# Will this change to a Trainium2 kernel pass its check?

The kernel runs 3 model parts in a row (internlm, longf, tinymoe) on the 8 cores of one Trainium2 chip. It is written with Tile and Bass and kept as a source tree under src/, which a build step joins into one file. The check builds it, runs it in the instruction-level simulator with the race detector on, and compares the outputs with a reference. The source before the change passes.

## The change

~~~diff
--- a/src/common/arena.py
+++ b/src/common/arena.py
@@ -9,16 +9,16 @@
 C = B + 38912
 LAST = C + 3 * PIECE
 assert LAST + 1152 <= 229344
-SLOTS = [A, B, A + PIECE, A + 2 * PIECE, R1 + 1664, R1 + 13952, C, B + PIECE, B + 2 * PIECE, R1 + 26240, C + PIECE, C + 2 * PIECE]
+SLOTS = [A, B, A + PIECE, A + 2 * PIECE, R1 + 1664, R1 + 13952, C, B + PIECE, B + 2 * PIECE, C + PIECE, C + 2 * PIECE, R1 + 26240]
 BANKS = {
     0: "x transposed (chunks 0..7); scores of units 6, 7 and 8; scores of longf units 12, 15; longf output, down and the sum of its parts; expert sum",
-    1: "x transposed (chunks 8..15); q/k transposed of tiles 3, 4; scores of unit 8; weights of unit 9; internlm output, the rest and tile 0; longf down; expert sum",
-    2: "q/k/v, even tiles; scores of unit 9; longf k of tile 0; weights of odd longf units; longf up; expert sum",
-    3: "q/k/v, odd tiles; scores of unit 9; longf q/v of tile 0; mix of odd longf units; longf up; gate, even",
-    4: "q/k transposed of tiles 0..2, weights of a unit transposed; x1 transposed; norms; up, even",
-    5: "scores, even units; internlm output for longf; longf k of tile 1; longf up; gate, odd; added slices",
-    6: "scores, odd units; internlm output for longf; longf q/v of tile 1; y0 turned back; longf down; up, odd",
-    7: "gates of the expert layer; mix of a unit; y0 of tile 0 turned back; longf down; rows of the expert layer (5 and 6 too); expert sum",
+    1: "x transposed (chunks 8..15); q/k transposed of tile 4; scores of unit 8; weights of unit 9; internlm output, the last tile for longf, tile 0 and the rest; longf down; expert sum",
+    2: "q/k/v, even tiles; scores of unit 9; longf k of the second tile; weights of odd longf units; longf up; y0 turned back; expert sum",
+    3: "q/k/v, odd tiles; internlm output for longf; scores of unit 9; longf q/v of the second tile; mix of odd longf units; longf up; y0 of tile 0 turned back; gate, even",
+    4: "q/k transposed of tiles 0..3, weights of a unit transposed; x1 transposed; norms; up, even",
+    5: "scores, even units; internlm output for longf; longf k of the first tile; longf up; gate, odd; added slices",
+    6: "scores, odd units; internlm output for longf; longf q/v of the first tile; longf down; up, odd",
+    7: "mix of a unit; gates of the expert layer; longf down; rows of the expert layer (5 and 6 too); expert sum",
 }
 class Places:
     def __init__(self, tensors):
--- a/src/internlm/deliver.py
+++ b/src/internlm/deliver.py
@@ -6,17 +6,18 @@
 def pe(k):
     pe, t, s = k.nc.tensor, k.t, k.s
     pe.wait_ge(s.yp, 2)
-    for n, (bank, rows, parts) in enumerate(((6, 128, [t.yT[:, j, b] for j in range(OWN) for b in range(BLOCKS)]), (7, FIRST, [t.yT0[:, b] for b in range(BLOCKS)]))):
+    pe.wait_ge(s.ge, 3)
+    for n, (bank, rows, parts) in enumerate(((2, 128, [t.yT[:, j, b] for j in range(OWN) for b in range(BLOCKS)]), (3, FIRST, [t.yT0[:, b] for b in range(BLOCKS)]))):
         for m, part in enumerate(parts):
             last = pe.transpose(k.bank16[bank][0:rows, 128 * m : 128 * m + 128], part, t.ident)
         last.then_inc(s.nt, 1)
 def act(k):
     a, t, s = k.nc.scalar, k.t, k.s
     a.wait_ge(s.nt, 1)
-    a.copy(t.yn.rearrange("t j n -> t (j n)"), k.bank16[6]).then_inc(s.nv, 1)
+    a.copy(t.yn.rearrange("t j n -> t (j n)"), k.bank16[2]).then_inc(s.nv, 1)
     a.wait_ge(s.x2s, X_OUT)
     a.wait_ge(s.nt, 2)
-    a.copy(t.yn0, k.bank16[7][0:FIRST, 0 : 128 * BLOCKS]).then_inc(s.nv, 1)
+    a.copy(t.yn0, k.bank16[3][0:FIRST, 0 : 128 * BLOCKS]).then_inc(s.nv, 1)
 def pool(k, ranks):
     g, t, s = k.nc.gpsimd, k.t, k.s
     for arm in g.switch_core_id(n=IDS):
--- a/src/longf/mlp.py
+++ b/src/longf/mlp.py
@@ -50,10 +50,11 @@
     if q == 0:
         if tile == 0:
             pe.wait_ge(s.xf, 1)
-            pe.wait_ge(s.ys, 2)
+            pe.wait_ge(s.ys, 3)
             k.stream.wait(pe, "bdown", "wd")
         else:
-            pe.wait_ge(s.nv, 2)
+            pe.wait_ge(s.me, FIRST_UNIT + UNITS)
+            pe.wait_ge(s.ex, FIRST_UNIT + UNITS)
         for lo, hi in parts:
             pe.matmul(y[:, lo:hi], t.quarter[32:33, :], t.rows[32:33, lo:hi], start=True, stop=False, skip_group_check=True)
     pe.wait_ge(s.ge, q + 1)
--- a/src/order/experts.py
+++ b/src/order/experts.py
@@ -6,7 +6,7 @@
     plan.load_pieces(k, 7, 15)
 def pe(k):
     enter.spread_pe(k)
-    warm.pe(k, 2, 2)
+    warm.pe(k, 2, 1)
     for e in range(5):
         experts.pe(k, "gate", e)
         experts.pe(k, "up", e)
--- a/src/order/longf.py
+++ b/src/order/longf.py
@@ -25,44 +25,38 @@
 def pe(k):
     for u in (10, 11, 12):
         attend.scores_pe(k, u)
+    first.first_pe(k, 0, 1)
     attend.turn_pe(k, 10)
-    first.first_pe(k, 0, 1)
+    attend.scores_pe(k, 13)
     attend.turn_pe(k, 11)
     attend.mix_pe(k, 10)
+    attend.scores_pe(k, 14)
     first.first_pe(k, 1, 2)
     attend.turn_pe(k, 12)
     attend.mix_pe(k, 11)
-    first.first_pe(k, 2, 4)
+    attend.scores_pe(k, 15)
+    first.first_pe(k, 2, 3)
+    attend.turn_pe(k, 13)
     attend.mix_pe(k, 12)
-    for u in (13, 14, 15):
-        attend.scores_pe(k, u)
-    first.rest_begin_pe(k, False)
-    first.rest_pe(k, False, 2, 0, 4)
-    attend.turn_pe(k, 13)
-    first.rest_pe(k, False, 2, 4, 8)
+    first.first_pe(k, 3, 4)
     attend.turn_pe(k, 14)
     attend.mix_pe(k, 13)
-    first.rest_pe(k, False, 3, 0, 4)
     attend.turn_pe(k, 15)
     attend.mix_pe(k, 14)
-    first.rest_pe(k, False, 3, 4, 8)
     attend.mix_pe(k, 15)
 def act(k):
-    for step, u in zip("xxtxttxxtxtt", (10, 11, 10, 12, 11, 12, 13, 14, 13, 15, 14, 15)):
+    for step, u in zip("xxtxtxtxtxtt", (10, 11, 10, 12, 11, 13, 12, 14, 13, 15, 14, 15)):
         (attend.exp_act if step == "x" else attend.turned_act)(k, u)
 def dve(k):
     steps = {"m": attend.max_dve, "w": attend.weigh, "o": attend.mixed_dve}
-    for step, u in zip("mmwmwowoo", (10, 11, 10, 12, 11, 10, 12, 11, 12)):
+    for step, u in zip("mmwmwomwomwomwowoo", (10, 11, 10, 12, 11, 10, 13, 12, 11, 14, 13, 12, 15, 14, 13, 15, 14, 15)):
         steps[step](k, u)
     first.first_dve(k)
-    for step, u in zip("mmwmwowoo", (13, 14, 13, 15, 14, 13, 15, 14, 15)):
-        steps[step](k, u)
-    first.rest_dve(k, False)
     gates.diagonal_dve(k)
 def pool(k):
     for arm in k.nc.gpsimd.switch_core_id(n=IDS):
+        scatter.send(k, arm)
         gather.first_part(k, arm)
-        scatter.send(k, arm)
         gather.rest_part(k, arm)
 PROGRAMS = (sp, pool, pe, act, dve)
 
--- a/src/order/mlp.py
+++ b/src/order/mlp.py
@@ -14,18 +14,18 @@
     mplan.load_pieces(k, 6, 7)
     enter.sent_sp(k, (0, 1, 2))
 def pe(k):
+    output.begin_pe(k)
+    first.rest_begin_pe(k, False)
+    for b in (2, 3):
+        first.rest_pe(k, False, b, 0, 8)
+    gates.pe(k)
+    output.pe(k)
     first.rest_begin_pe(k, True)
-    first.rest_pe(k, True, 2, 0, 8)
-    gates.pe(k)
-    output.begin_pe(k)
-    first.rest_pe(k, True, 3, 0, 4)
-    output.pe(k)
-    first.rest_pe(k, True, 3, 4, 8)
     output.pair_pe(k)
-    warm.pe(k, 2, 5)
+    first.rest_pe(k, True, 2, 0, 4)
     mlp.turn_pe(k)
-    warm.pe(k, 4, 5)
-    deliver.pe(k)
+    first.rest_pe(k, True, 2, 4, 8)
+    first.rest_pe(k, True, 3, 0, 8)
     for q in range(3):
         mlp.up_pe(k, q)
     for tile in range(2):
@@ -40,12 +40,11 @@
         enter.pick_pe(k)
         enter.pair_pe(k)
         enter.spread_scale_pe(k)
-        warm.pe(k, 15, 5)
-    enter.idle_pe(k, 16, 5)
+    deliver.pe(k)
+    warm.pe(k, 8, 5)
 def act(k):
     output.act(k)
     k.nc.scalar.preload_act_table_set("gelu_apprx_tanh_and_others")
-    deliver.act(k)
     for q in range(3):
         mlp.gelu_act(k, q)
     k.nc.scalar.preload_act_table_set("natural_log_exp_and_others")
@@ -55,11 +54,13 @@
     for _ in enter.owners(k.nc.scalar):
         enter.squares_act(k)
         enter.rms_act(k)
+    deliver.act(k)
 def dve(k):
+    first.rest_dve(k, False)
     gates.dve(k)
     output.dve(k)
+    mlp.turned_dve(k)
     first.rest_dve(k, True)
-    mlp.turned_dve(k)
     output.rest_dve(k)
     for tile in range(2):
         parts.copy(k, tile, k.nc.vector)
@@ -70,11 +71,10 @@
         enter.scaled_dve(k)
 def pool(k):
     mlp.share_pool(k)
-    first.add_pool(k)
-    deliver.pool(k, range(4, 8))
     parts.pool(k, 0)
     parts.pool(k, 1)
+    first.add_pool(k)
     enter.pool(k)
-    deliver.pool(k, range(4))
+    deliver.pool(k, range(8))
 PROGRAMS = (sp, pool, pe, act, dve)
 
--- a/src/tinymoe/experts.py
+++ b/src/tinymoe/experts.py
@@ -7,7 +7,7 @@
     pe, t, s, j = k.nc.tensor, k.t, k.s, PIECES.index((kind, e))
     if j == 0:
         pe.wait_ge(s.hs, SOURCES)
-        pe.wait_ge(s.ge, 3)
+        pe.wait_ge(s.nv, 2)
     if e >= 2:
         pe.wait_ge(s.sl if kind == "gate" else s.hd, e - 1)
     w, acc = getattr(t, f"piece{j}"), rows(k, kind, e)
--- a/src/tinymoe/plan.py
+++ b/src/tinymoe/plan.py
@@ -24,7 +24,7 @@
     zone_a = [(s.tx, 2 * TILES), (s.sq, there(TILES - 1)), (s.acc, TILES)]
     units = [(s.pv, UNITS)]
     sends = [(s.nt, 2), (s.x1s, MIX_OUT), (s.x1ps, PART_OUT), (s.x2s, X_OUT)]
-    return [[(s.tx, 6), (s.sq, 9)], [], zone_a, zone_a, units, units, [(s.lo, 1)], [(s.oo, 3)], [(s.oo, 3)], sends, [(s.up, 3)], [(s.dn, 2), (s.yp, 2)]][j]
+    return [[(s.tx, 6), (s.sq, 9)], [], zone_a, zone_a, units, units, [(s.lo, 1)], [(s.oo, 3)], [(s.oo, 3)], [(s.up, 3)], [(s.dn, 2), (s.yp, 2)], sends][j]
 def small(k):
     parts = [(k.t.gt, k.ins["tinymoe_gates"][:]), (k.t.gm, k.ins["tinymoe_g_m"].rearrange("(p c) -> p c", c=CHUNKS))]
     return [(*k.stream.book(name, 1), *part) for name, part in zip(("gates", "gm"), parts)]
~~~

## Review

Nothing has been printed yet besides the change itself, which reorders the programs, moves banks and permutes SLOTS. Which files make up the source tree under src, so the files behind the changed names can be found?

~~~text
$ wc -l src/*
    1 src/NAME
  206 src/build.py
   33 src/common/arena.py
   42 src/common/consts.py
   27 src/common/exchange.py
   28 src/common/layernorm.py
    5 src/common/matmul.py
    6 src/common/root.py
   22 src/common/routes.py
   63 src/common/softmax.py
   30 src/common/stream.py
    6 src/common/types.py
    9 src/common/warm.py
   44 src/internlm/attend.py
   25 src/internlm/config.py
   47 src/internlm/deliver.py
   27 src/internlm/gather.py
   23 src/internlm/heads.py
   29 src/internlm/norm.py
   72 src/internlm/output.py
   56 src/internlm/plan.py
   45 src/internlm/project.py
   23 src/internlm/turn.py
   38 src/longf/attend.py
   17 src/longf/config.py
   35 src/longf/finish.py
   27 src/longf/handover.py
   64 src/longf/mlp.py
   42 src/longf/output.py
   33 src/longf/parts.py
   44 src/longf/plan.py
   41 src/longf/project.py
   12 src/longf/scatter.py
   48 src/main.py
  271 src/order/attention.py
   36 src/order/experts.py
   67 src/order/longf.py
   79 src/order/mlp.py
   10 src/schedule.py
   12 src/tinymoe/config.py
   29 src/tinymoe/down.py
   76 src/tinymoe/enter.py
   38 src/tinymoe/experts.py
   21 src/tinymoe/gates.py
   49 src/tinymoe/plan.py
   51 src/tinymoe/reduce.py
 2009 total
~~~

The listing shows 46 files, with the changed orders in src/order/longf.py and src/order/mlp.py and the bank table in src/common/arena.py. Which banks, semaphores and waits do the functions of src/internlm/output.py use?

~~~text
$ cat -n src/internlm/output.py | sed -n '1,72p'
1	from src.common.matmul import accumulate
2	from src.common.types import ALU
3	from src.internlm.config import BLOCKS, FIRST, HEAD_CHUNKS, MIX_IN, OWN, PART_IN, TILE0, UNITS, block
4	def chunks(k, slot, b, tokens=slice(0, 128)):
5	    t = k.t
6	    return [(block(t.wo[:, c], b), t.mixT[:, slot, c // 2, c % 2, tokens]) for c in range(HEAD_CHUNKS)]
7	def next_pe(k, slot, bank, free):
8	    pe, t, s, own = k.nc.tensor, k.t, k.s, slot < OWN
9	    for sem, value in free:
10	        pe.wait_ge(sem, value)
11	    pe.wait_ge(getattr(s, f"x1t{slot}"), MIX_IN)
12	    for b in range(2):
13	        out = k.bank[bank][:, 128 * b : 128 * b + 128]
14	        if own:
15	            pe.matmul(out, block(t.xo[:, slot], b), t.ident, start=b == 0, stop=False, skip_group_check=True)
16	        last = accumulate(pe, out, chunks(k, slot, b), new=b == 0 and not own, done=not own)
17	    if not own:
18	        last.then_inc(s.pp, 1)
19	def add_pe(k, j, bank):
20	    k.nc.tensor.wait_ge(getattr(k.s, f"x1p{j}"), PART_IN)
21	    part = k.t.pr[:, j, 0:2].rearrange("p b t -> p (b t)")
22	    k.nc.tensor.matmul(k.bank[bank][:, 0:256], k.t.ident, part, start=False, stop=True, skip_group_check=True).then_inc(k.s.ob, 1)
23	def part_dve(k, j, bank):
24	    k.nc.vector.wait_ge(k.s.pp, j + 1)
25	    k.nc.vector.tensor_copy(k.t.pf[:, j, 0:2].rearrange("p b t -> p (b t)"), k.bank[bank][:, 0:256]).then_inc(k.s.pc, 1)
26	def next_dve(k, j, bank):
27	    k.nc.vector.wait_ge(k.s.ob, j + 1)
28	    k.nc.vector.tensor_copy(k.t.yT[:, j, 0:2].rearrange("p b t -> p (b t)"), k.bank[bank][:, 0:256]).then_inc(k.s.yb0, 1)
29	def first_pe(k, lo, hi):
30	    pe, t, s, y = k.nc.tensor, k.t, k.s, k.bank[1].rearrange("p (b t) -> p b t", b=BLOCKS)
31	    if lo == 0:
32	        pe.wait_ge(getattr(s, f"x1t{TILE0}"), MIX_IN)
33	        for sem, value in ((s.te, UNITS), (s.pc, 2), (s.yb0, 2)):
34	            pe.wait_ge(sem, value)
35	    for b in range(lo, hi):
36	        last = accumulate(pe, y[:, b], chunks(k, TILE0, b), new=b == 0, done=False)
37	        last = pe.matmul(y[:, b, 0:FIRST], block(t.xo0, b), t.ident[0:FIRST, 0:FIRST], start=False, stop=b == BLOCKS - 1, skip_group_check=True)
38	    if hi == BLOCKS:
39	        last.then_inc(s.oo, 1)
40	def rest_block(k, b):
41	    return k.bank[1][:, 256 * (b - 2) : 256 * (b - 1)]
42	def rest_begin_pe(k, own):
43	    pe, t, s = k.nc.tensor, k.t, k.s
44	    pe.wait_ge(s.ys, 2 if own else 1)
45	    for b in (2, 3) if own else ():
46	        for j in range(OWN):
47	            out = rest_block(k, b)[:, 128 * j : 128 * j + 128]
48	            pe.matmul(out, block(t.xo[:, j], b), t.ident, start=b == 2 and j == 0, stop=False, skip_group_check=True)
49	def rest_pe(k, own, b, first, end):
50	    t, tiles = k.t, slice(0, OWN) if own else slice(OWN, 2 * OWN)
51	    pairs = ((block(t.wo[:, c], b), t.mixT[:, tiles, c // 2, c % 2]) for c in range(first, end))
52	    new = not own and b == 2 and first == 0
53	    last = accumulate(k.nc.tensor, rest_block(k, b), pairs, new=new, done=end == HEAD_CHUNKS)
54	    if b == BLOCKS - 1 and end == HEAD_CHUNKS:
55	        last.then_inc(k.s.oo, 1)
56	def first_dve(k):
57	    dve, t, y = k.nc.vector, k.t, k.bank[1].rearrange("p (b t) -> p b t", b=BLOCKS)
58	    dve.wait_ge(k.s.oo, 1)
59	    dve.tensor_copy(t.pf0, y[:, :, FIRST:128])
60	    dve.tensor_copy(t.own0, y[:, :, 0:FIRST]).then_inc(k.s.ys, 1)
61	def rest_dve(k, own):
62	    dve, t, rest = k.nc.vector, k.t, k.bank[1].rearrange("p (b j t) -> p j b t", b=2, j=OWN)
63	    dve.wait_ge(k.s.oo, 3 if own else 2)
64	    dve.tensor_copy(t.own if own else t.pf[:, :, 2:4], rest).then_inc(k.s.ys, 1)
65	def add_pool(k):
66	    g, t, s = k.nc.gpsimd, k.t, k.s
67	    g.wait_ge(s.x1p2, PART_IN)
68	    g.wait_ge(s.ys, 1)
69	    g.tensor_tensor(t.yT0, t.own0, t.pr0, ALU.add).then_inc(s.yp, 1)
70	    g.wait_ge(s.x1p3, PART_IN)
71	    g.wait_ge(s.ys, 3)
72	    g.tensor_tensor(t.yT[:, :, 2:4], t.own, t.pr[:, :, 2:4], ALU.add).then_inc(s.yp, 1)
~~~

output.py lines 43 to 55 put the rest products into bank 1 behind ys, and lines 56 to 72 hand on ys and yp. In src/longf/mlp.py, which banks do turn_pe, up_pe and down_pe use, and behind which waits?

~~~text
$ cat -n src/longf/mlp.py | sed -n '1,64p'
1	from src.common.exchange import send_all
2	from src.common.matmul import accumulate
3	from src.common.routes import IDS, order, rank
4	from src.common.types import ACT
5	from src.longf.config import CHUNKS, FIRST_UNIT, HALF, HIDDEN, MATES, UNITS, X1_IN
6	ROWS = (2, 3, 5)
7	def turn_pe(k):
8	    pe, s = k.nc.tensor, k.s
9	    pe.wait_ge(s.te, FIRST_UNIT + UNITS)
10	    pe.wait_ge(s.xb, 1)
11	    for c in range(3):
12	        last = pe.transpose(k.bank16[4][:, 128 * c : 128 * c + 128], k.t.x1b[:, 128 * c : 128 * c + 128], k.t.ident)
13	    last.then_inc(s.xt, 1)
14	def turned_dve(k):
15	    k.nc.vector.wait_ge(k.s.xt, 1)
16	    k.nc.vector.tensor_copy(k.t.x1T.rearrange("p c h t -> p (c h t)"), k.bank16[4][:, 0:HALF]).then_inc(k.s.xv, 1)
17	def share_pool(k):
18	    g, t, s = k.nc.gpsimd, k.t, k.s
19	    for arm in g.switch_core_id(n=IDS):
20	        g.wait_ge(s.xv, 1)
21	        me = rank(arm)
22	        own = (t.xg[:, me % MATES].rearrange("p c h t -> p (c h t)"), t.x1T.rearrange("p c h t -> p (c h t)"), 0)
23	        send_all(g, arm, {peer: [own] for peer in order(me)[::2]}, s.x4r, s.x4s)
24	def out_sp(k):
25	    k.nc.sync.wait_ge(k.s.xv, 1)
26	def up_pe(k, q):
27	    pe, t, s, acc = k.nc.tensor, k.t, k.s, k.bank[ROWS[q]]
28	    if q == 0:
29	        k.stream.wait(pe, "bup", "wu")
30	        pe.wait_ge(s.me, FIRST_UNIT + UNITS)
31	    for f in range(2):
32	        lo = 128 * (2 * q + f)
33	        ones = t.ones[0:1, :].unsqueeze(1).to_broadcast([1, 2, 128])
34	        pe.matmul(acc[:, 256 * f : 256 * f + 256], t.rows[0:1, lo : lo + 128], ones, start=f == 0, stop=False, skip_group_check=True)
35	    if q == 0:
36	        pe.wait_ge(s.x4r, X1_IN)
37	    for f in range(2):
38	        lo = 128 * (2 * q + f)
39	        pairs = ((t.wu[:, c, lo : lo + 128], t.xg[:, :, c % 3, c // 3]) for c in range(CHUNKS))
40	        last = accumulate(pe, acc[:, 256 * f : 256 * f + 256], pairs, new=False)
41	    last.then_inc(s.up, 1)
42	def gelu_act(k, q):
43	    k.nc.scalar.wait_ge(k.s.up, q + 1)
44	    k.nc.scalar.activation(k.t.hid[:, 2 * q : 2 * q + 2].rearrange("p f t -> p (f t)"), k.bank[ROWS[q]], ACT.Gelu_apprx_tanh).then_inc(k.s.ge, 1)
45	def output_of(k, tile):
46	    return k.every[:, 6 * tile : 6 * tile + 2].rearrange("p b n -> p (b n)")[:, 0:768]
47	def down_pe(k, tile, q):
48	    pe, t, s, y = k.nc.tensor, k.t, k.s, output_of(k, tile)
49	    parts = ((0, 512), (512, 768))
50	    if q == 0:
51	        if tile == 0:
52	            pe.wait_ge(s.xf, 1)
53	            pe.wait_ge(s.ys, 2)
54	            k.stream.wait(pe, "bdown", "wd")
55	        else:
56	            pe.wait_ge(s.nv, 2)
57	        for lo, hi in parts:
58	            pe.matmul(y[:, lo:hi], t.quarter[32:33, :], t.rows[32:33, lo:hi], start=True, stop=False, skip_group_check=True)
59	    pe.wait_ge(s.ge, q + 1)
60	    for f in (2 * q, 2 * q + 1):
61	        for lo, hi in parts:
62	            last = pe.matmul(y[:, lo:hi], t.hid[:, f, 128 * tile : 128 * tile + 128], t.wd[:, f, lo:hi], start=False, stop=f == HIDDEN - 1, skip_group_check=True)
63	    if q == 2:
64	        last.then_inc(s.dn, 1)
~~~

In mlp.py up uses banks 2, 3, 5 behind me (line 30), and line 46 gives down tile 1 banks 6 and 7. In the new order of mlp.py gates.pe stands after the rest False products, and the new table keeps its bank 7. Which bank does src/tinymoe/gates.py write, and who reads it behind which waits?

~~~text
$ cat -n src/tinymoe/gates.py | sed -n '1,21p'
1	from src.common.types import ALU
2	from src.longf.config import FIRST_UNIT, UNITS
3	from src.tinymoe.config import EXPERTS, TOKENS
4	def diagonal_dve(k):
5	    dve, t, gp = k.nc.vector, k.t, k.s.gp
6	    k.stream.wait(dve, "gates")
7	    dve.wait_ge(k.s.idl, 16)
8	    dve.tensor_copy(t.gtf, t.gt).then_inc(gp, 1)
9	    dve.wait_ge(gp, 1)
10	    for e in range(EXPERTS):
11	        last = dve.tensor_scalar(t.diag[:, e], t.ident[0:TOKENS, 0:TOKENS], t.gtf[:, e : e + 1], None, ALU.mult)
12	    last.then_inc(gp, 1)
13	def pe(k):
14	    pe, t, s = k.nc.tensor, k.t, k.s
15	    pe.wait_ge(s.gp, 2)
16	    pe.wait_ge(s.me, FIRST_UNIT + UNITS)
17	    pe.matmul(k.bank[7][:, 0 : EXPERTS * TOKENS], t.ones[0:TOKENS, :], t.diag.rearrange("t e u -> t (e u)"), start=True, stop=True).then_inc(s.gq, 1)
18	def dve(k):
19	    dve, t, s = k.nc.vector, k.t, k.s
20	    dve.wait_ge(s.gq, 1)
21	    dve.tensor_copy(t.gb.rearrange("p e t -> p (e t)"), k.bank[7][:, 0 : EXPERTS * TOKENS]).then_inc(s.gp, 1)
~~~

gates.py line 17 is bank 7 behind me and read at line 21. In src/internlm/gather.py, what do first_part and rest_part wait on and send, now that scatter.send comes first?

~~~text
$ cat -n src/internlm/gather.py | sed -n '1,27p'
1	from src.common.exchange import send_all
2	from src.common.routes import order, rank
3	from src.internlm.config import FIRST, GROUP, MATES, ORDER, TILE0, slot_of
4	def tile(k, arm, i):
5	    g, t, s, me = k.nc.gpsimd, k.t, k.s, rank(arm)
6	    g.wait_ge(s.me, GROUP * (ORDER.index(i) + 1))
7	    die, m = divmod(me, MATES)
8	    slot = slot_of(die, i)
9	    to, mine = t.mixT[:, slot, m], t.mine[:, i].rearrange("e (h t) -> e h t", h=GROUP)
10	    if slot == TILE0:
11	        part = lambda a, h, n: a[:, h, FIRST * n : FIRST * n + FIRST]
12	        parts = [(part(to, h, n), part(mine, h, n0), 0) for h in range(GROUP) for n, n0 in enumerate((die, 1 - die))]
13	    else:
14	        parts = [(to.rearrange("e h t -> e (h t)"), t.mine[:, i], 0)]
15	    send_all(g, arm, {peer: parts for peer in order(me)[::2]}, getattr(s, f"x1t{slot}"), s.x1s, rows=4 * len(parts))
16	def part(k, arm, j):
17	    k.nc.gpsimd.wait_ge(k.s.pc, j + 1)
18	    flat = lambda a: a[:, j, 0:2].rearrange("p b t -> p (b t)")
19	    send_all(k.nc.gpsimd, arm, {rank(arm) ^ MATES: [(flat(k.t.pr), flat(k.t.pf), 0)]}, getattr(k.s, f"x1p{j}"), k.s.x1ps)
20	def first_part(k, arm):
21	    k.nc.gpsimd.wait_ge(k.s.ys, 1)
22	    flat = lambda a: a.rearrange("p b t -> p (b t)")
23	    send_all(k.nc.gpsimd, arm, {rank(arm) ^ MATES: [(flat(k.t.pr0), flat(k.t.pf0), 0)]}, k.s.x1p2, k.s.x1ps)
24	def rest_part(k, arm):
25	    k.nc.gpsimd.wait_ge(k.s.ys, 2)
26	    moves = [(k.t.pr[:, j, 2:4].rearrange("p b t -> p (b t)"), k.t.pf[:, j, 2:4].rearrange("p b t -> p (b t)"), 0) for j in range(2)]
27	    send_all(k.nc.gpsimd, arm, {rank(arm) ^ MATES: moves}, k.s.x1p3, k.s.x1ps)
~~~

The lines show that first_part waits on ys. Still open is the longf attention side that shares banks with the moved PE work. In src/longf/attend.py, which banks and waits do scores, turn, mix, exp and weigh use?

~~~text
$ cat -n src/longf/attend.py | sed -n '1,38p'
1	from src.common import softmax
2	from src.common.consts import RANKED
3	from src.longf.config import FIRST_UNIT, HALO, HEADS
4	def where(u):
5	    t, h = divmod(u - FIRST_UNIT, HEADS)
6	    return t, h, 256 + 128 * t
7	def scores_bank(k, u):
8	    return k.bank[(5, 6, 0)[(u - FIRST_UNIT) % 3]]
9	def scores_pe(k, u):
10	    t, h, n = where(u)
11	    if u == FIRST_UNIT:
12	        free = [(k.s.ld, 2), (k.s.la, 2), (k.s.con, RANKED)]
13	    else:
14	        free = {1: [], 2: [(k.s.ex, FIRST_UNIT)]}.get(u - FIRST_UNIT, [(k.s.ex, u - 2)])
15	    if u == FIRST_UNIT + HEADS:
16	        free = [*free, (k.s.x2h, HALO)]
17	    rows, b = slice(64 * (h % 2), 64 * (h % 2) + 64), h // 2
18	    masks = [(k.t.near, 128)] if t == 0 else [(k.t.far, 0), (k.t.near, 256)]
19	    softmax.scores_pe(k, u, scores_bank(k, u), [(k.t.q[rows, b, 128 * t : 128 * t + 128], k.t.kk[rows, b, 0:n], 0)], masks, free)
20	def max_dve(k, u):
21	    softmax.max_dve(k, u, scores_bank(k, u), where(u)[2])
22	def exp_act(k, u):
23	    softmax.exp_act(k, u, scores_bank(k, u), where(u)[2])
24	def weigh(k, u):
25	    softmax.weigh(k, u, where(u)[2])
26	def turn_pe(k, u):
27	    softmax.turn_pe(k, u, where(u)[2], k.bank16[4 - 2 * (u % 2)], [(k.s.te, u - 1)])
28	def turned_act(k, u):
29	    softmax.turned(k, u, where(u)[2], k.bank16[4 - 2 * (u % 2)], k.nc.scalar)
30	def mix_bank(k, u):
31	    return k.bank[7 - 4 * (u % 2)][0:64, 0:128]
32	def mix_pe(k, u):
33	    t, h, n = where(u)
34	    free = [(k.s.me, max(u - 1, FIRST_UNIT))]
35	    softmax.mix_pe(k, u, mix_bank(k, u), [k.t.vv[:, j, 64 * h : 64 * h + 64] for j in range(n // 128)], free)
36	def mixed_dve(k, u):
37	    t, h, n = where(u)
38	    softmax.mixed(k, u, mix_bank(k, u), k.t.lmix[:, h, 128 * t : 128 * t + 128], k.nc.vector)
~~~

Still open are the common softmax steps that the longf units call. Which waits and rotating buffers does src/common/softmax.py set for each step?

~~~text
$ cat -n src/common/softmax.py | sed -n '1,63p'
1	from src.common.matmul import accumulate
2	from src.common.types import ACT, ALU, X
3	SECOND = 10
4	POOLED = (0, 3)
5	def ring(k, name, u, n):
6	    return getattr(k.t, name if u < SECOND else name + "2")[:, u % 2, 0:n]
7	def counted(u):
8	    return sum((v in POOLED) == (u in POOLED) for v in range(u + 1))
9	def weighed(k, engine, u):
10	    engine.wait_ge(k.s.nw if u in POOLED else k.s.nm, counted(u))
11	def scores_pe(k, u, s, parts, masks, free):
12	    pe = k.nc.tensor
13	    for sem, value in free:
14	        pe.wait_ge(sem, value)
15	    todo = [(a, b, lo, True) for a, b, lo in parts] + [(k.t.ident, m, lo, False) for m, lo in masks]
16	    for n, (a, b, lo, new) in enumerate(todo):
17	        last = pe.matmul(s[:, lo : lo + b.shape[-1]], a, b, start=new, stop=n == len(todo) - 1, skip_group_check=True)
18	    last.then_inc(k.s.sc, 1)
19	def max_dve(k, u, s, n):
20	    k.nc.vector.wait_ge(k.s.sc, u + 1)
21	    k.nc.vector.tensor_reduce(k.t.stat[:, u, 0:1], s[:, 0:n], X, ALU.max, negate=True).then_inc(k.s.mx, 1)
22	def exp_act(k, u, s, n):
23	    act = k.nc.scalar
24	    if u >= 2:
25	        weighed(k, act, u - 2)
26	    act.wait_ge(k.s.mx, u + 1)
27	    act.activation(ring(k, "p", u, n), s[:, 0:n], ACT.Exp, bias=k.t.stat[:, u, 0:1], accum_out=k.t.stat[:, u, 1:2]).then_inc(k.s.ex, 1)
28	def reciprocal_dve(k, u):
29	    k.nc.vector.wait_ge(k.s.ex, u + 1)
30	    k.nc.vector.reciprocal(k.t.stat[:, u, 2:3], k.t.stat[:, u, 1:2]).then_inc(k.s.rc, 1)
31	def weigh(k, u, n):
32	    engine, nm = (k.nc.gpsimd, k.s.nw) if u in POOLED else (k.nc.vector, k.s.nm)
33	    if u not in POOLED:
34	        reciprocal_dve(k, u)
35	    if u >= 2:
36	        engine.wait_ge(k.s.pt, u - 1)
37	    engine.wait_ge(k.s.rc, u + 1)
38	    engine.tensor_scalar(ring(k, "pn", u, n), ring(k, "p", u, n), k.t.stat[:, u, 2:3], None, ALU.mult).then_inc(nm, 1)
39	def turn_pe(k, u, n, bank, free):
40	    pe = k.nc.tensor
41	    for sem, value in free:
42	        pe.wait_ge(sem, value)
43	    weighed(k, pe, u)
44	    for lo in range(0, n, 128):
45	        last = pe.transpose(bank[:, lo : lo + 128], ring(k, "pn", u, n)[:, lo : lo + 128], k.t.ident)
46	    last.then_inc(k.s.pt, 1)
47	def turned(k, u, n, bank, engine):
48	    if u >= 2:
49	        engine.wait_ge(k.s.pv, u - 1)
50	    engine.wait_ge(k.s.pt, u + 1)
51	    copy = engine.tensor_copy if engine is k.nc.vector else engine.copy
52	    copy(ring(k, "pT", u, n), bank[:, 0:n]).then_inc(k.s.te, 1)
53	def mix_pe(k, u, mix, values, free):
54	    pe = k.nc.tensor
55	    for sem, value in free:
56	        pe.wait_ge(sem, value)
57	    pe.wait_ge(k.s.te, u + 1)
58	    weights = ring(k, "pT", u, 128 * len(values))
59	    accumulate(pe, mix, ((v, weights[:, 128 * j : 128 * j + 128]) for j, v in enumerate(values))).then_inc(k.s.pv, 1)
60	def mixed(k, u, mix, dst, engine):
61	    engine.wait_ge(k.s.pv, u + 1)
62	    copy = engine.tensor_copy if engine is k.nc.vector else engine.copy
63	    copy(dst, mix).then_inc(k.s.me, 1)
~~~

The lines show that scores use banks 5, 6, 0, turns 4 and 2, mixes 7 and 3. Where does src/common/arena.py place the tiles, and who shares R1, A, B and C with the permuted SLOTS?

~~~text
$ cat -n src/common/arena.py | sed -n '1,33p'
1	from src.common.types import BF, F32
2	CONST = 16512
3	R1 = CONST + 3136
4	R2 = R1 + 43904
5	R4 = R2 + 41504
6	A = R4 + 10336
7	PIECE = 12288
8	B = A + 3 * PIECE
9	C = B + 38912
10	LAST = C + 3 * PIECE
11	assert LAST + 1152 <= 229344
12	SLOTS = [A, B, A + PIECE, A + 2 * PIECE, R1 + 1664, R1 + 13952, C, B + PIECE, B + 2 * PIECE, R1 + 26240, C + PIECE, C + 2 * PIECE]
13	BANKS = {
14	    0: "x transposed (chunks 0..7); scores of units 6, 7 and 8; scores of longf units 12, 15; longf output, down and the sum of its parts; expert sum",
15	    1: "x transposed (chunks 8..15); q/k transposed of tiles 3, 4; scores of unit 8; weights of unit 9; internlm output, the rest and tile 0; longf down; expert sum",
16	    2: "q/k/v, even tiles; scores of unit 9; longf k of tile 0; weights of odd longf units; longf up; expert sum",
17	    3: "q/k/v, odd tiles; scores of unit 9; longf q/v of tile 0; mix of odd longf units; longf up; gate, even",
18	    4: "q/k transposed of tiles 0..2, weights of a unit transposed; x1 transposed; norms; up, even",
19	    5: "scores, even units; internlm output for longf; longf k of tile 1; longf up; gate, odd; added slices",
20	    6: "scores, odd units; internlm output for longf; longf q/v of tile 1; y0 turned back; longf down; up, odd",
21	    7: "gates of the expert layer; mix of a unit; y0 of tile 0 turned back; longf down; rows of the expert layer (5 and 6 too); expert sum",
22	}
23	class Places:
24	    def __init__(self, tensors):
25	        self.tensors, self.used = tensors, set()
26	    def __getattr__(self, name):
27	        self.used.add(name)
28	        return self.tensors[name]
29	def place(nc, places):
30	    return Places({n: nc.alloc_sbuf_tensor_at(n, list(shape), dtype, offset=at)[:] for n, (at, shape, dtype) in places.items()})
31	def banks(nc):
32	    every = nc.alloc_psum_tensor("banks", [128, 8, 512], F32)
33	    return [every[:, b] for b in range(8)], [every[:, b].bitcast(BF) for b in range(8)], every[:]
~~~

The open hazard on memory is the piece loads against tiles that now live longer. In src/tinymoe/plan.py, which piece takes which slot, which waits come before its load, and which slots are reused?

~~~text
$ cat -n src/tinymoe/plan.py | sed -n '1,49p'
1	from src.common.arena import LAST, R1, R2, R4, SLOTS
2	from src.common.stream import SHORT
3	from src.common.types import BF, F32
4	from src.internlm.config import MIX_OUT, PART_OUT, TILES, UNITS
5	from src.internlm.norm import there
6	from src.longf.config import X_OUT
7	from src.tinymoe.config import CHUNKS, PIECES
8	PLACES = {
9	    "h": (R1 + 41600, (128, 3, 12, 32), BF), "y2": (R2 + 28288, (96, 1536), BF), "part": (R2 + 3712, (128, 12, 96), BF),
10	    "sg": (R2 + 19072, (128, 2, 4, 96), F32), "hid3": (R2 + 12928, (128, 2, 4, 96), BF),
11	    "got": (R4, (128, 8, 96), BF), "goth": (R4 + 1536, (64, 8, 96), BF), "gm": (R4 + 6400, (128, 12), BF), "gt": (R4 + 6432, (96, 5), BF),
12	    "gtf": (R4 + 6464, (96, 5), F32), "gb": (R4 + 6496, (128, 5, 96), F32), "xn": (R4 + 8416, (128, 384), BF), "hown": (R4 + 9184, (64, 12, 32), BF), "hx": (R2 + 32128, (64, 3, 12, 32), BF),
13	    "tb": (R4 + 9952, (96, 192), BF), "onesf": (LAST, (64, 64), F32), "pickr": (LAST + 256, (64, 32), F32), "picked": (LAST + 384, (64, 12, 32), BF), "diag": (R2 + 19072, (96, 5, 96), BF),
14	    **{f"piece{j}": (SLOTS[j % len(SLOTS)], (128, 4, 1536) if kind == "down" else (128, 12, 512), BF) for j, (kind, _) in enumerate(PIECES)},
15	}
16	LOCAL = "gp gq rq xs hp hw hr hs mg mu sl sb hd dw yy pd pa sm su".split()
17	REMOTE = [*(f"x5r{r}" for r in range(3)), "x6r0", "x6r1", "x7r"]
18	SENT = ["x5s", "x6s", "x7s"]
19	EARLY = 9
20	def room(k, j):
21	    s = k.s
22	    if j >= len(SLOTS):
23	        return [(s.mg, 1), (s.mu, 1), (s.mg, 2)][j - len(SLOTS) : j - len(SLOTS) + 1]
24	    zone_a = [(s.tx, 2 * TILES), (s.sq, there(TILES - 1)), (s.acc, TILES)]
25	    units = [(s.pv, UNITS)]
26	    sends = [(s.nt, 2), (s.x1s, MIX_OUT), (s.x1ps, PART_OUT), (s.x2s, X_OUT)]
27	    return [[(s.tx, 6), (s.sq, 9)], [], zone_a, zone_a, units, units, [(s.lo, 1)], [(s.oo, 3)], [(s.oo, 3)], sends, [(s.up, 3)], [(s.dn, 2), (s.yp, 2)]][j]
28	def small(k):
29	    parts = [(k.t.gt, k.ins["tinymoe_gates"][:]), (k.t.gm, k.ins["tinymoe_g_m"].rearrange("(p c) -> p c", c=CHUNKS))]
30	    return [(*k.stream.book(name, 1), *part) for name, part in zip(("gates", "gm"), parts)]
31	def parts_of(k, j):
32	    kind, e = PIECES[j]
33	    dst, src = getattr(k.t, f"piece{j}"), k.ins["tinymoe_w_" + kind][e]
34	    if kind == "down":
35	        src, step = src.rearrange("(f p) n -> p f n", p=128), 1
36	    else:
37	        src, step = src.rearrange("(p c) n -> p c n", c=CHUNKS), 2 if j < EARLY else 4
38	    return [(dst[:, c : c + step], src[:, c : c + step]) for c in range(0, dst.shape[1], step)]
39	def load_parts(k, j, lo, hi):
40	    name, parts = f"piece{j}", parts_of(k, j)
41	    if lo == 0:
42	        for sem, value in room(k, j):
43	            k.nc.sync.wait_ge(sem, value)
44	        k.stream.book(name, len(parts))
45	    for n, part in list(zip(k.stream.numbers[name], parts))[lo:hi]:
46	        k.stream.start(n, *part, SHORT if j < EARLY else None)
47	def load_pieces(k, lo, hi):
48	    for j in range(lo, hi):
49	        load_parts(k, j, 0, CHUNKS)
~~~

The internlm tiles yT, yT0 and yn are now used in the late deliver steps, and own and pr0 are last read in add_pool. Where does src/internlm/plan.py place them, by which bytes?

~~~text
$ cat -n src/internlm/plan.py | sed -n '1,56p'
1	from src.common.arena import A, B, C, PIECE, R1, R4
2	from src.common.routes import IDS, rank
3	from src.common.types import BF, F32
4	from src.internlm.config import CHUNKS, FIRST, HEAD_CHUNKS, MATES, OWN, TILES, columns_of, tile_of
5	W = B + PIECE
6	PLACES = {
7	    "gain": (R1, (128, 16), BF), "cs": (R1 + 32, (128, 2, 5, 64), BF), "ssq": (R1 + 1312, (128, 8), F32), "rms": (R1 + 1344, (128, 8), F32),
8	    "lnv": (R1 + 1376, (128, 8), F32), "stat": (R1 + 1408, (128, 16, 4), F32), "rot": (R1 + 1664, (128, 2, 4, 3, 64), F32),
9	    "qk": (R1 + 7808, (128, 2, 3, 128), BF), "qkT": (R1 + 9344, (128, 3, 640), BF), "v": (R1 + 13184, (128, 5, 128), BF), "hT": (R1 + 14464, (128, 2, 16, 128), BF),
10	    "p": (R1 + 22656, (128, 2, 640), BF), "pn": (R1 + 25216, (128, 2, 640), BF), "pT": (R1 + 27776, (128, 2, 640), BF),
11	    "mine": (R1 + 30336, (128, 5, 256), BF), "xo": (R1 + 32896, (128, 2, 512), BF), "xo0": (R1 + 34944, (64, 512), BF),
12	    "yT": (R1 + 36992, (128, 2, 4, 128), BF), "yT0": (R1 + 39040, (128, 4, 64), BF), "yn": (R1 + 39552, (128, 2, 512), BF), "yn0": (R1 + 38528, (64, 512), BF),
13	    "junk": (R4, (128, 2048), BF),
14	    "x": (A, (128, 5, 2048), BF), "wq": (A + 20480, (128, 16, 256), BF), "wk": (A + 28672, (128, 16, 128), BF), "wv": (A + 32768, (128, 16, 128), BF),
15	    "wo": (W, (128, 8, 512), BF), "mixT": (W + 8192, (128, 5, 4, 2, 128), BF),
16	    "pf": (B + 3 * PIECE, (128, 2, 4, 128), BF), "pr": (R4 + 4096, (128, 2, 4, 128), BF), "pf0": (R1 + 35968, (128, 4, 64), BF), "pr0": (R1 + 36480, (128, 4, 64), BF),
17	    "own": (C + 34560, (128, 2, 2, 128), F32), "own0": (R1 + 26240, (128, 4, 64), F32),
18	}
19	LOCAL = "idl con sq tx xe acc rp ra ve kt ke sc mx ex rc nm nw pt te pv me pp pc ob yb0 oo ys yp nt nv".split()
20	REMOTE = [*(f"x1t{n}" for n in range(5)), *(f"x1p{n}" for n in range(4)), "y0r"]
21	SENT = ["x1s", "x1ps", "y0s"]
22	def rows_of_x(k, i):
23	    return k.t.x[:, i], k.ins["internlm_x"][128 * i : 128 * i + 128, :]
24	def load(k):
25	    t, ins, load = k.t, k.ins, k.stream.load
26	    by_chunk = lambda n: ins["internlm_" + n].rearrange("(p c) n -> p c n", c=CHUNKS)
27	    half = lambda dst, n, h: (dst[:, 8 * h : 8 * h + 8], by_chunk(n)[:, 8 * h : 8 * h + 8])
28	    load("x0", rows_of_x(k, 0))
29	    load("gain", (t.gain, ins["internlm_g_a"].rearrange("(p c) -> p c", c=CHUNKS)))
30	    numbers = {w: k.stream.book(w, 2) for w in ("wk", "wv")}
31	    for h in range(2):
32	        for w in ("wk", "wv"):
33	            k.stream.start(numbers[w][h], *half(getattr(t, w), "w_" + w[1], h))
34	        if h == 0:
35	            load("x1", rows_of_x(k, 1))
36	    load("wq", half(t.wq, "w_q", 0), half(t.wq, "w_q", 1))
37	    load("x2", rows_of_x(k, 2))
38	    by_tile = lambda n: ins["internlm_" + n].rearrange("(i p) e -> p i e", p=128)
39	    load("turn", (t.cs[:, 0], by_tile("cos")), (t.cs[:, 1], by_tile("sin")))
40	def load_more(k):
41	    for i in range(3, TILES):
42	        k.stream.load(f"x{i}", rows_of_x(k, i))
43	def load_output(k):
44	    t, x = k.t, k.ins["internlm_x"]
45	    numbers = k.stream.book("xo", 4), k.stream.book("wo", 4)
46	    for arm in k.nc.sync.switch_core_id(n=IDS):
47	        die = rank(arm) // MATES
48	        rows = x[128 * tile_of(die, 0) : 128 * tile_of(die, OWN)].rearrange("(j p) n -> p j n", j=OWN)
49	        w = k.ins["internlm_w_o"].rearrange("(d c p) n -> d p c n", c=HEAD_CHUNKS, p=128)[die]
50	        own, own0, weights = [], [], []
51	        for lo, to, n in columns_of(rank(arm)):
52	            own.append((t.xo[:, :, to : to + n], rows[:, :, lo : lo + n]))
53	            own0.append((t.xo0[:, to : to + n], x[FIRST * die : FIRST * die + FIRST, lo : lo + n]))
54	            weights += [(t.wo[:, c : c + 4, to : to + n], w[:, c : c + 4, lo : lo + n]) for c in range(0, HEAD_CHUNKS, 4)]
55	        for j, part in zip((*numbers[0], *numbers[1]), (*own, *own0, *weights)):
56	            k.stream.start(j, *part)
~~~

The longf tiles may share bytes with the late internlm tiles. Where does src/longf/plan.py place its tiles, and which waits come before its loads?

~~~text
$ cat -n src/longf/plan.py | sed -n '1,44p'
1	from src.common.arena import C, R2
2	from src.common.stream import SHORT
3	from src.common.types import BF, F32
4	from src.longf.config import B_3, B_K, B_Q, B_V, HALF, QUARTER
5	PLACES = {
6	    "q": (R2, (128, 2, 256), BF), "kk": (R2 + 1024, (128, 2, 384), BF), "vv": (R2 + 2560, (128, 3, 192), BF),
7	    "lx": (R2 + 3712, (128, 2, 6, 128), BF), "p2": (R2 + 6784, (128, 2, 384), BF), "lown": (R2 + 8320, (128, 6, 64), BF), "lmix": (R2 + 9088, (64, 3, 256), BF),
8	    "mixo": (R2 + 10624, (128, 6, 64), BF), "tmp": (R2 + 11392, (128, 384), F32), "x1": (R2 + 12928, (128, 384), F32),
9	    "x1b": (R2 + 14464, (128, 384), BF), "x1T": (R2 + 15232, (128, 3, 2, 64), BF), "xg": (R2 + 16000, (128, 4, 3, 2, 64), BF), "hid": (R2 + 19072, (128, 6, 256), BF),
10	    "part2": (R2 + 22144, (128, 2, 768), BF), "w3": (R2 + 22144, (128, 6, 128), BF), "pn2": (R2 + 25216, (128, 2, 384), BF), "pT2": (R2 + 26752, (128, 2, 384), BF), "got2": (R2 + 28288, (128, 4, 384), BF), "x1l": (R2 + 31360, (128, 384), BF),
11	    "y1b": (R2 + 34432, (128, 384), BF), "rows": (R2 + 35200, (128, 1536), BF), "vec": (R2 + 38272, (128, 4, 384), BF),
12	    "bn": (R2 + 41408, (128, 6), F32), "mv": (R2 + 41440, (128, 2), F32),
13	    "ln": (R2 + 41472, (128, 8), F32),
14	    "wq2": (C, (128, 6, 192), BF), "wk2": (C + 2304, (128, 6, 192), BF), "wv2": (C + 4608, (128, 6, 192), BF), "wo2": (C + 6912, (128, 6, 768), BF),
15	    "wu": (C + 16128, (128, 6, 768), BF), "wd": (C + 25344, (128, 6, 768), BF),
16	}
17	LOCAL = "lk lq ld la xl wj lo st pr rs ct xb xf xt xv up ge dn dc dd zz yb".split()
18	REMOTE = ["x2r0", "x2r1", "x2h", *(f"x{n}{r}" for n in ("3r", "4b") for r in range(4)), "x4r", "y1r"]
19	SENT = ["x2s", "x2hs", "x3s", "x4s", "x4bs", "y1s"]
20	def heads(k):
21	    loads = []
22	    for dst, n in ((k.t.wk2, "w_k"), (k.t.wq2, "w_q"), (k.t.wv2, "w_v")):
23	        rows = k.ins["longf_" + n].rearrange("(m r) n -> r m n", r=QUARTER)
24	        parts = [(dst[:, 0:4], rows[0:128]), *((dst[64 * a : 64 * a + 64, 4:6], rows[128:QUARTER, a::2]) for a in range(2))]
25	        loads += [(j, *part) for j, part in zip(k.stream.book("heads_" + n, len(parts)), parts)]
26	    return loads
27	def load_biases(k):
28	    row = lambda n, lo, hi: k.ins["longf_" + n][lo:hi].unsqueeze(0)
29	    parts = ((B_V, "b_v", 0, 192), (B_Q, "b_q", 0, 192), (B_K, "b_k", 0, 128), (B_3 + 64, "b_k", 128, 192))
30	    k.stream.load("biases", *((k.t.rows[64:65, at : at + hi - lo], row(n, lo, hi)) for at, n, lo, hi in parts))
31	def small(k):
32	    row = lambda n, lo, hi: k.ins["longf_" + n][lo:hi].unsqueeze(0)
33	    half = lambda n, h: row(n, HALF * h, HALF * h + HALF).to_broadcast([64, HALF])
34	    names = {"bo": [(k.t.rows[0:1, 768:1536], row("b_o", 0, 768))]}
35	    names["vec"] = [(k.t.vec[64 * h : 64 * h + 64, j], half(n, h)) for j, n in enumerate(("g_a", "b_a", "g_m", "b_m")) for h in range(2)]
36	    names |= {n: [(k.t.rows[part : part + 1, 0:768], row(bias, 0, 768))] for n, bias, part in (("bup", "b_up", 0), ("bdown", "b_down", 32))}
37	    return [(j, *part) for name, parts in names.items() for j, part in zip(k.stream.book(name, len(parts)), parts)]
38	def load_rows(k, name, lo=0, hi=6):
39	    dst, source = {"wo2": (k.t.wo2, "w_o"), "wu": (k.t.wu, "w_up"), "wd": (k.t.wd, "w_down")}[name]
40	    src = k.ins["longf_" + source].rearrange("(c p) n -> p c n", p=128)
41	    if lo == 0:
42	        k.stream.book(name, 6)
43	    for c in range(lo, hi):
44	        k.stream.start(k.stream.numbers[name][c], dst[:, c], src[:, c], SHORT)
~~~

The late deliver steps now come after enter. In src/internlm/deliver.py, what do the Pool part and the rest wait on, and what do they send or count?

~~~text
$ cat -n src/internlm/deliver.py | sed -n '1,47p'
1	from src.common.exchange import send
2	from src.common.routes import CORES, EIGHT, IDS, rank, to_any
3	from src.internlm.config import BLOCKS, FIRST, MATES, MIX_OUT, OWN, PART_OUT, columns_of, tile_of
4	from src.longf.config import X_OUT
5	SENDS = 2 * (OWN + 1)
6	def pe(k):
7	    pe, t, s = k.nc.tensor, k.t, k.s
8	    pe.wait_ge(s.yp, 2)
9	    for n, (bank, rows, parts) in enumerate(((6, 128, [t.yT[:, j, b] for j in range(OWN) for b in range(BLOCKS)]), (7, FIRST, [t.yT0[:, b] for b in range(BLOCKS)]))):
10	        for m, part in enumerate(parts):
11	            last = pe.transpose(k.bank16[bank][0:rows, 128 * m : 128 * m + 128], part, t.ident)
12	        last.then_inc(s.nt, 1)
13	def act(k):
14	    a, t, s = k.nc.scalar, k.t, k.s
15	    a.wait_ge(s.nt, 1)
16	    a.copy(t.yn.rearrange("t j n -> t (j n)"), k.bank16[6]).then_inc(s.nv, 1)
17	    a.wait_ge(s.x2s, X_OUT)
18	    a.wait_ge(s.nt, 2)
19	    a.copy(t.yn0, k.bank16[7][0:FIRST, 0 : 128 * BLOCKS]).then_inc(s.nv, 1)
20	def pool(k, ranks):
21	    g, t, s = k.nc.gpsimd, k.t, k.s
22	    for arm in g.switch_core_id(n=IDS):
23	        me = rank(arm)
24	        if me not in ranks:
25	            continue
26	        die = me // MATES
27	        for lo, at, n in columns_of(me):
28	            for j in range(OWN):
29	                row = 128 * tile_of(die, j)
30	                g.wait_ge(s.nv, 1)
31	                send(g, to_any(arm, 0), t.y0[row : row + 128, lo : lo + n], t.yn[:, j, at : at + n], s.y0r, s.y0s)
32	            g.wait_ge(s.nv, 2)
33	            send(g, to_any(arm, 0), t.y0[FIRST * die : FIRST * die + FIRST, lo : lo + n], t.yn0[:, at : at + n], s.y0r, s.y0s)
34	def arrived_sp(k):
35	    sp, s = k.nc.sync, k.s
36	    sp.wait_ge(s.x1s, MIX_OUT)
37	    sp.wait_ge(s.x1ps, PART_OUT)
38	    sp.wait_ge(s.y0s, EIGHT * SENDS)
39	    for arm in sp.switch_core_id(n=IDS):
40	        if rank(arm) == 0:
41	            sp.wait_ge(s.y0r, EIGHT * CORES * SENDS)
42	    sp.clobber_nop([sp.lower_ap(k.t.y0)])
43	    sp.nop().then_inc(s.y0d, 1)
44	def rest_sp(k):
45	    for arm in k.nc.sync.switch_core_id(n=IDS):
46	        if rank(arm) == 0:
47	            k.nc.sync.wait_ge(k.s.pa, 2)
~~~

deliver.pe waits yp and writes banks that the diff moves to 2 and 3; room lists waits per piece. Still open are main.py and the stage starts. Does the changed kernel pass?

## Verdict

1. The change interleaves longf units with first_pe, moves rest False to mlp, and puts deliver after enter, on banks 2 and 3.
2. Order: softmax.py lines 22-63 against the new PE, ACT and DVE lists give no cycle; turn 12 needs te 11, mix 11 needs te 12, score 15 needs ex 13, each produced earlier.
3. Bank 1: rest False waits ys 1, rest True ys 2, down tile 0 now ys 3, so own is read first.
4. Banks 6 and 7: down tile 1 lost nv 2, but deliver left these banks; me and ex cover mixes and scores, and gates.dve precedes the ys 3 count on DVE.
5. Banks 2 and 3: deliver waits ge 3; gate 0 waits nv 2.
6. Memory: piece9 (C+12288 to C+24576) overlays wo2 and wu, closed by up 3; piece10 overlays wu, wd and own, closed by dn 2 and yp 2; piece11 ends at R1+38528 where yn0 begins, and nt 2 plus the send counts cover yT, own0 and pr0.
7. The heaviest risk is rest_part in longf waiting ys 2 from mlp: a barrier between stages would deadlock. main.py is unread, so this is open; the waits at plan.py line 27 make stage overlap likely.

Forecast: passes.

## The check

~~~text
tile_stack_internlm_longf_tinymoe.py: 44 modules, 1844 lines
Relative error of output 0 in the simulator: 3.482e-03
Relative error of output 1 in the simulator: 5.736e-03
Relative error of output 2 in the simulator: 6.972e-03
1 passed
~~~

## What the pass rests on

The check passed with three small errors, and the new wait on nv in src/tinymoe/experts.py is one that bank 3 leans on. Which waits stand at gate 0, and which products follow them?

~~~text
$ cat -n src/tinymoe/experts.py | sed -n '1,38p'
1	from src.common.types import ACT, ALU
2	from src.tinymoe.config import BLOCKS, CHUNKS, PIECES, SOURCES, TOKENS
3	BANK = {"gate": (3, 5), "up": (4, 6)}
4	def rows(k, kind, e):
5	    return k.bank[BANK[kind][e % 2]][:, 0 : BLOCKS * TOKENS]
6	def pe(k, kind, e):
7	    pe, t, s, j = k.nc.tensor, k.t, k.s, PIECES.index((kind, e))
8	    if j == 0:
9	        pe.wait_ge(s.hs, SOURCES)
10	        pe.wait_ge(s.nv, 2)
11	    if e >= 2:
12	        pe.wait_ge(s.sl if kind == "gate" else s.hd, e - 1)
13	    w, acc = getattr(t, f"piece{j}"), rows(k, kind, e)
14	    parts = len(k.stream.numbers[f"piece{j}"])
15	    for n in range(parts):
16	        k.stream.wait_part(pe, f"piece{j}", n)
17	        for f in range(BLOCKS):
18	            for c in range(CHUNKS // parts * n, CHUNKS // parts * (n + 1)):
19	                y = acc[:, TOKENS * f : TOKENS * f + TOKENS]
20	                last = pe.matmul(y, w[:, c, 128 * f : 128 * f + 128], t.h[:, :, c], start=f == c == 0, stop=c == CHUNKS - 1, skip_group_check=True)
21	    last.then_inc(s.mg if kind == "gate" else s.mu, 1)
22	def silu_act(k, e):
23	    a, s = k.nc.scalar, k.s
24	    if e >= 2:
25	        a.wait_ge(s.hd, e - 1)
26	    a.wait_ge(s.mg, e + 1)
27	    a.activation(k.t.sg[:, e % 2].rearrange("p f t -> p (f t)"), rows(k, "gate", e), ACT.Silu).then_inc(s.sl, 1)
28	def hidden_dve(k, e):
29	    dve, t, s = k.nc.vector, k.t, k.s
30	    dve.wait_ge(s.sl, e + 1)
31	    gate = t.gb[:, e].unsqueeze(1).to_broadcast([128, BLOCKS, TOKENS])
32	    dve.tensor_tensor(t.sg[:, e % 2], t.sg[:, e % 2], gate, ALU.mult).then_inc(s.sb, 1)
33	    if e >= 2:
34	        dve.wait_ge(s.dw, e - 1)
35	    dve.wait_ge(s.sb, e + 1)
36	    dve.wait_ge(s.mu, e + 1)
37	    up = rows(k, "up", e).rearrange("p (f t) -> p f t", f=BLOCKS)
38	    dve.tensor_tensor(t.hid3[:, e % 2], t.sg[:, e % 2], up, ALU.mult).then_inc(s.hd, 1)
~~~

The bank table printed before the verdict gives bank 3 to the even gates, and line 3 of experts.py agrees. Where do gate, up and down stand in PIECES in src/tinymoe/config.py, and does gate 0 come first?

~~~text
$ cat -n src/tinymoe/config.py | sed -n '1,12p'
1	WIDTH, FEATURES, TOKENS = 1536, 512, 96
2	EXPERTS = 5
3	CHUNKS = 12
4	BLOCKS = 4
5	SOURCES, ROWS = 3, 32
6	HALF = 384
7	SLICE = 192
8	GROUPS = (3, 2, 1, 0)
9	ROWS_IN, ROWS_OUT = 2, 8 * 2
10	SUM_IN, SUM_OUT = 4 * 4, 8 * 4
11	PIECES = [("gate", 0), ("up", 0), ("gate", 1), ("up", 1), ("down", 0), ("gate", 2), ("up", 2), ("down", 1),
12	          ("gate", 3), ("up", 3), ("down", 2), ("gate", 4), ("up", 4), ("down", 3), ("down", 4)]
~~~

Whether the check would report a missing wait at gate 0 depends on how the race detector decides. Which lines of the library speak of the race detector and how it decides?

~~~text
$ grep -rnE 'RaceCondition|race detect|vector clock|happens.before' lib/concourse
(library or docs, not printed)
~~~

experts.py line 3 gives gate 0 bank 3 and line 10 holds the nv wait; the grep pointed to lib/concourse/race_detector.pyi lines 41 to 141. What does that stub say of ordering, and of a PSUM bank conflict?

~~~text
$ cat -n lib/concourse/race_detector.pyi | sed -n '1,75p'
(library or docs, not printed)
~~~

The stub showed a clock of an engine and a class that covers, among other cases, two engines that use one PSUM bank in the same group of 32 partitions with no order between them. Gate 0 writes bank 3 (experts.py line 3), where deliver.act reads the turned rows of tile 0. Does the check report a race once line 10 is gone?

The wait on nv at line 10 of src/tinymoe/experts.py guards bank 3. deliver.act, now last on ACT in src/order/mlp.py, copies yn0 out of bank 3 and then counts nv to 2. Gate 0 starts new products in bank 3 on PE. The waits on ge are met by the gelu reads, which now stand before that copy on ACT, so they do not order it, and no printed line ties hs to it. Without the wait, nothing in the lines read orders the ACT read before the PE write, so the race detector should stop the run with a race on PSUM bank 3.

~~~diff
--- a/src/tinymoe/experts.py
+++ b/src/tinymoe/experts.py
@@ -7,7 +7,6 @@
     pe, t, s, j = k.nc.tensor, k.t, k.s, PIECES.index((kind, e))
     if j == 0:
         pe.wait_ge(s.hs, SOURCES)
-        pe.wait_ge(s.nv, 2)
     if e >= 2:
         pe.wait_ge(s.sl if kind == "gate" else s.hd, e - 1)
     w, acc = getattr(t, f"piece{j}"), rows(k, kind, e)
~~~

Data race: the race detector should report a RaceCondition, likely in its PsumBankConflict form, between the PE gate 0 matmul on bank 3 and the ACT copy into yn0; no deadlock and no build refusal.

~~~text
tile_stack_internlm_longf_tinymoe.py: 44 modules, 1843 lines
E   concourse.bass_interp.WorkerRaceCondition: Worker process crashed during simulation: 1 (exit code 1), 2 (exit code 1), 3 (exit code 1), 4 (exit code 1)
E   Worker 1 raised bass_rust.PsumBankConflict: PSUM bank conflict (core 0): PE WRITE(banks) and the earlier Activation READ(banks) both use PSUM bank 3, partitions 0-31, and nothing orders them: the earlier instruction is Activation instruction #83 and engine PE is only synchronized with Activation instructions through #81. Two engines may not access one 2048-byte PSUM bank within the same 32-partition quadrant at the same time, reads included and whether or not their bytes overlap (here partitions 0-63 on Activation and 0-127 on PE): the bank is one single-ported RAM per partition and the hardware does not arbitrate. On trn2 the NEFF runs to completion and NRT reports TRAINIUM_NC_ERROR_TYPE_PSUM_COLLISION (NRT_EXEC_COMPLETED_WITH_ERR, code 1004), a colliding read can return corrupted data and a colliding Activation or DVE write is mostly dropped; measured for every pairing of a PE write, an Activation read or write and a DVE read or write in one block, clean across quadrants and across banks. Order the two with a semaphore wait, or put them on different banks. (neuron-cc's schedule
E   Prior Instruction I-52656 : ACT TensorCopy wait:S[nt]>=2 out=[dt.bfloat16@timed_kernel/yn0_127_set:[[512, 64], [1, 512]]] in=[dt.bfloat16@banks_set+3072:[[8192, 64], [1, 512]]]  update:S[nv]++1 layer=timed_kernel
E   Current Instruction I-56129 :  PE Matmult wait:S[ring15]>=32 out=[dt.float32@banks_set+1536:[[4096, 128], [1, 96]]] in=[dt.bfloat16@timed_kernel/h_173_set:[[1152, 128], [384, 3], [1, 32]], dt.bfloat16@timed_kernel/piece0_192_set:[[6144, 128], [1, 128]]] start_tensor_calc=True stop_tensor_calc=False tile_size=(128, 128) tile_position=(0, 0)  layer=timed_kernel
E   Prior READ AP: PhysicalAccessPattern(ap=[[8192, 64], [1, 512]], offset=3072, dtype=dt.bfloat16, dynamic_ap_info=None, memref='banks', memsetref='banks_set', shape_register=None, bass_ap=None)
E   Current WRITE AP: PhysicalAccessPattern(ap=[[4096, 128], [1, 96]], offset=1536, dtype=dt.float32, dynamic_ap_info=None, memref='banks', memsetref='banks_set', shape_register=None, bass_ap=None)
E   Prior Instruction Traceback:
E     File "test_sim_stack_internlm_longf_tinymoe.py", line 1161, in test_tile_stack_internlm_longf_tinymoe
E       _rtest()
E     File "test_sim_stack_internlm_longf_tinymoe.py", line 867, in test_tile_stack_internlm_longf_tinymoe
E       _ret = tile_stack_internlm_longf_tinymoe_kernel(tc, ins, outs)
E     File "src/main.py:45, in tile_stack_internlm_longf_tinymoe_kernel
E       section(k, name, programs, begun and getattr(k.s, begun), {n: getattr(k.s, sem) for n, sem in outputs.items()})
E     File "src/main.py:25, in section
E       program(k)
E     File "src/order/mlp.py:57, in order_mlp__act
E       internlm_deliver__act(k)
E     File "src/internlm/deliver.py:20, in internlm_deliver__act
E       a.copy(t.yn0, k.bank16[3][0:internlm_config__FIRST, 0 : 128 * internlm_config__BLOCKS]).then_inc(s.nv, 1)
E   Current Instruction Traceback:
E     File "test_sim_stack_internlm_longf_tinymoe.py", line 1161, in test_tile_stack_internlm_longf_tinymoe
E       _rtest()
E     File "test_sim_stack_internlm_longf_tinymoe.py", line 867, in test_tile_stack_internlm_longf_tinymoe
E       _ret = tile_stack_internlm_longf_tinymoe_kernel(tc, ins, outs)
E     File "src/main.py:45, in tile_stack_internlm_longf_tinymoe_kernel
E       section(k, name, programs, begun and getattr(k.s, begun), {n: getattr(k.s, sem) for n, sem in outputs.items()})
E     File "src/main.py:25, in section
E       program(k)
E     File "src/order/experts.py:11, in order_experts__pe
E       tinymoe_experts__pe(k, "gate", e)
E     File "src/tinymoe/experts.py:19, in tinymoe_experts__pe
E       last = pe.matmul(y, w[:, c, 128 * f : 128 * f + 128], t.h[:, :, c], start=f == c == 0, stop=c == tinymoe_config__CHUNKS - 1, skip_group_check=True)
E   (The other workers' errors are in this exception's `raised`, and on stderr.)
1 failed
~~~

## Why

The change moves deliver.pe to banks 2 and 3 and deliver.act to the end of ACT's program in src/order/mlp.py. Gate 0 on PE writes bank 3 too, and line 10 of src/tinymoe/experts.py makes it wait until nv is 2, the count that deliver.act completes with its copy into yn0. With that wait the check passed; without it, the race detector raised PsumBankConflict for core 0, naming ACT's yn0 copy and PE's gate 0 matmul on bank 3. The runs do not isolate the reordered longf units, the permuted SLOTS or the other changed waits. To carry away: gate 0 waited for ge 3, raised by the gelu reads, before the change and for nv 2, raised by the yn0 copy, after it, and both passed; the changed version without the nv wait failed.

Read before the verdict: src/internlm/output.py:1-72, src/longf/mlp.py:1-64, src/tinymoe/gates.py:1-21, src/internlm/gather.py:1-27, src/longf/attend.py:1-38, src/common/softmax.py:1-63, src/common/arena.py:1-33, src/tinymoe/plan.py:1-49, src/internlm/plan.py:1-56, src/longf/plan.py:1-44, src/internlm/deliver.py:1-47.
